# Will this change to a Trainium2 kernel pass its check?

The kernel runs 3 model parts in a row (unet, mamba780, pythia1b) on the 8 cores of one Trainium2 chip. It is written with Tile and Bass and kept as a source tree under src/, which a build step joins into one file. The check builds it, runs it in the instruction-level simulator with the race detector on, and compares the outputs with a reference. The source before the change passes.

## The change

~~~diff
--- a/src/common/consts.py
+++ b/src/common/consts.py
@@ -7,12 +7,13 @@
     ("qsel", "const", 1056, (128, 32), BF),
     ("epsc", "const", 1120, (128, 2), F32),
     ("mhalf", "const", 1152, (128, 1), F32),
-    ("spare", "const", 1216, (128, 1), F32),
+    ("spare", "const", 1216, (128, 4), F32),
     ("negmask", "const", 1376, (128, 128), BF),
     ("sel", "const", 1632, (96, 6, 128), BF),
     ("nsel", "const", 3168, (96, 6), BF),
     ("pswap", "const", 3200, (128, 128), F32),
-    ("dtap", "const", 5184, (128, 5, 4, 128), BF),
+    ("dtap", "const", 5184, (128, 3, 4, 128), BF),
+    ("btap", "const", 8256, (128, 4, 32), BF),
     ("rsel", "const", 1184, (10, 3), BF),
     ("ga", "late", 10752, (128, 128), F32),
     ("gb", "late", 11264, (128, 128), F32),
@@ -70,4 +71,5 @@
         g.memset(t[64:65, :], 1.0)
     g.memset(s.vaug[:, :, :, 64:65], 1.0)
     g.memset(s.vrow_p[:], 0.0)
+    g.memset(s.vrow_t[:, 384:512], 0.0)
 
--- a/src/common/kit.py
+++ b/src/common/kit.py
@@ -20,6 +20,8 @@
     def own(self, ap, n):
         cut = bass.ds(self.pid * n, n)
         return ap[cut] if ap.ndim == 1 else ap[:, cut]
+    def low(self):
+        return bass.ds(self.nc.s_assert_within(self.pid * 32 + 3072, 3072, 3296), 32)
     def own_row(self):
         return bass.ds(self.pid, 1)
     def shared(self, ap):
--- a/src/common/tables.py
+++ b/src/common/tables.py
@@ -1,3 +1,3 @@
-def ahead(k, function):
-    return k.nc.scalar.activation(k.s.spare[:], k.s.mhalf[:], function)
+def ahead(k, function, n=0):
+    return k.nc.scalar.activation(k.s.spare[:, n : n + 1], k.s.mhalf[:], function)
 
--- a/src/common/vectors.py
+++ b/src/common/vectors.py
@@ -8,9 +8,9 @@
     ("gamf", "const", 4480, (128, 12), F32),
     ("skipv", "const", 4544, (128, 3), F32),
     ("dtc", "const", 4576, (96, 5), F32),
-    ("vm", "const", 4608, (128, 23), F32),
+    ("vm", "const", 4608, (128, 19), F32),
     ("vp", "const", 4704, (128, 80), F32),
-    ("vrow_t", "w_pythia", 36864, (4, 640), BF),
+    ("vrow_t", "w_pythia", 36864, (4, 512), BF),
     ("vrow_p", "w_pythia", 38144, (80, 128), BF),
     ("vrow_g", "w_pythia", 38400, (3, 128), BF),
     ("vrow_h", "w_pythia", 38656, (6, 128), BF),
@@ -20,7 +20,7 @@
 ]
 UNET = ("g_r1", "b_r1", "b_c1c", "time", "g_r2", "b_r2", "b_c2c", "g_at", "b_at", "b_o")
 HEAD = dict(bq_own=0, bk_own=1, bv_own=2, bq_sh=3, bk_sh=4, bv_sh=5)
-G_O = 20
+G_O = 16
 COLS = dict(g_a=(0, 16), b_a=(16, 16), g_m=(32, 16), b_m=(48, 16), b_q=(64, 2), b_k=(66, 2), b_v=(68, 2), b_up=(70, 8), cos=(78, 1), sin=(79, 1))
 def head(s, name):
     return s.vu[:, HEAD[name] : HEAD[name] + 1]
@@ -45,17 +45,17 @@
 def mamba(k):
     s, i = k.s, k.i
     taps, g = i["mamba780_taps"][:, :], i["mamba780_g_a"]
-    return [(3, s.vrow_t, [(s.vrow_t[:, 0:384], k.own(taps, 384)), (s.vrow_t[:, 384:640], taps[:, 3072:3328])]),
+    return [(3, s.vrow_t, [(s.vrow_t[:, 0:384], k.own(taps, 384)), (s.vrow_t[:, 480:512], taps[:, k.low()])]),
             (4, s.vrow_g, [(s.vrow_g[:], i["mamba780_g_o"][:].rearrange("(r c) -> r c", c=128))]),
             (5, s.dtsrc, [(s.dtsrc[n : n + 1, :], i["mamba780_" + name][:].unsqueeze(0)) for n, name in enumerate(("dt_bias", "a_log", "skip"))]),
             (6, s.gam, [(s.gam[:, 0:10], g[0:1280].rearrange("(p c) -> p c", c=10)), (s.gam[:, 10:12], g[1280:1536].rearrange("(p c) -> p c", c=2))])]
 def turn_mamba(k):
     nc, s = k.nc, k.s
     t = nc.tensor
-    for n in range(5):
+    for n in range(4):
         t.matmul(k.bank(6, 128, 4, 4 * n), lhsT=s.vrow_t[:, 128 * n : 128 * n + 128], rhs=s.ident[0:4, 0:4], start=True, stop=True)
     t.matmul(k.bank(6, 128, 3, G_O), lhsT=s.vrow_g[:], rhs=s.ident[0:3, 0:3], start=True, stop=True)
-    nc.vector.tensor_copy(s.vm[:], k.bank(6, 128, 23))
+    nc.vector.tensor_copy(s.vm[:], k.bank(6, 128, 19))
     nc.vector.tensor_copy(s.gamf[:], s.gam[:])
     nc.vector.tensor_copy(s.dtrow[:].rearrange("r (a b) -> r a b", a=3)[:, :, 0:6], s.dtsrc[:].unsqueeze(1).broadcast_to([3, 3, 6]))
     t.matmul(k.bank(6, 96, 3, 32), lhsT=s.dtrow[:], rhs=s.ident[0:3, 0:3], start=True, stop=True)
--- a/src/loads.py
+++ b/src/loads.py
@@ -31,7 +31,9 @@
 def qkv(k):
     s, i = k.s, k.i
     u, half = i["mamba780_w_u"], [(0, 5), (5, 10)]
-    return 2, repeated(s.wdt, i["mamba780_w_dt"][:, :], [(0, 10)]) + repeated(s.wu, k.own(u[:, :], 384), half) + repeated(s.wbc, u[:, 3072:3328], half)
+    low = u[:, k.low()]
+    return 2, (repeated(s.wdt, i["mamba780_w_dt"][:, :], [(0, 10)]) + repeated(s.wu, k.own(u[:, :], 384), half)
+               + [(s.wdb, s.wdb[:, 0:10, 96:128], rows(low[0:1280], 10)), (s.wdb, s.wdb[:, 10:12, 96:128], rows(low[1280:1536], 2))])
 def scores(k):
     s, i = k.s, k.i
     return 10, repeated(s.wz, i["mamba780_w_z"][:, :], [(0, 5), (5, 10)])
--- a/src/mamba/gates.py
+++ b/src/mamba/gates.py
@@ -13,9 +13,10 @@
         nc.scalar.activation(s.gate[:, n, :], s.wtmp[:], FN.Silu).then_inc(k.act, 1)
 def grams(k):
     nc, s = k.nc, k.s
-    with k.tc.tile_critical(name="mamba_grams", done={(k.pe, 1): [s.act5[:]], (k.act, 1): [s.gt[:], *k.whole(0)]}):
+    with k.tc.tile_critical(name="mamba_grams", done={(k.pe, 1): [s.bcall[:]], (k.act, 1): [s.gt[:], *k.whole(0)]}):
         for b, at, n in PAIRS:
-            m = nc.tensor.matmul(k.bank(0, 128, n, at), lhsT=s.act5[:, 3, 128 * b : 128 * b + 128], rhs=s.act5[:, 4, T - n : T], start=True, stop=True)
+            for q in range(4):
+                m = nc.tensor.matmul(k.bank(0, 128, n, at), lhsT=s.bcall[:, q, 128 * b : 128 * b + 128], rhs=s.bcall[:, 4 + q, T - n : T], start=q == 0, stop=q == 3)
         m.then_inc(k.pe, 1)
         nc.scalar.wait_ge(k.pe, 1)
         nc.scalar.copy(s.gt[:], k.bank(0, 128, 768)).then_inc(k.act, 1)
--- a/src/mamba/intake.py
+++ b/src/mamba/intake.py
@@ -8,6 +8,7 @@
     g.memset(s.sel5[:], 0.0)
     g.affine_select(out=s.sel5[:], in_=s.sel5[:], compare_op=OP.not_equal, fill=1.0, base=0, pattern=[[-1, 5], [1, 128]], channel_multiplier=-5)
     g.memset(s.u[:, :, UH - 3 : UH], 0.0)
+    g.memset(s.ub[:, UH - 3 : UH], 0.0)
     g.memset(s.ones96[:], 1.0)
 def local_moves(k):
     nc, s = k.nc, k.s
--- a/src/mamba/plan.py
+++ b/src/mamba/plan.py
@@ -3,16 +3,16 @@
     ("wz", "w_mamba", 0, (128, 12, 384), BF),
     ("wmo", "w_mamba", 9216, (128, 24, 192), BF),
     ("wu", "w_mamba", 18432, (128, 12, 384), BF),
-    ("wbc", "w_mamba", 27648, (128, 12, 256), BF),
-    ("wdt", "w_mamba", 33792, (128, 12, 6), BF),
-    ("wdt96", "w_mamba", 33952, (128, 12, 96), BF),
+    ("wdt", "w_mamba", 33024, (128, 12, 6), BF),
+    ("wdb", "w_mamba", 33184, (128, 12, 128), BF),
     *[(f"xf{n}", "late", 2560 + 1536 * n, (128, 2, 384), BF) for n in range(5)],
     ("mgall0", "late", 0, (128, 8, 384), BF),
     ("mgall1", "late", 6144, (128, 8, 384), BF),
     ("mgall2", "w_mamba", 0, (128, 8, 384), BF),
     ("xg", "act", 0, (128, 12, 384), BF),
     ("sel5", "w_unet", 15616, (26, 5, 128), BF),
-    ("act5", "act", 10752, (128, 5, 384), BF),
+    ("act3", "act", 10752, (128, 3, 384), BF),
+    ("bcall", "w_mamba", 27648, (32, 8, 384), BF),
     ("gate", "act", 14592, (128, 3, 384), BF),
     ("rbc", "act", 16896, (128, 384), F32),
     ("parts", "act", 18432, (96, 384), BF),
@@ -21,7 +21,9 @@
     *[(f"mloc{n}", "act", 23040 + 768 * n, (128, 384), BF) for n in range(3)],
     ("xres", "act", 25344, (128, 3, 192), BF),
     *[(f"y1_{n}", "act", 26496 + 384 * n, (128, 192), BF) for n in range(3)],
-    ("u", "act", 27648, (128, 5, 400), BF),
+    ("u", "act", 27648, (128, 3, 400), BF),
+    ("ub", "act", 30048, (128, 400), BF),
+    ("bcl", "act", 30848, (32, 384), BF),
     ("sq", "act", 31648, (128, 4, 384), BF),
     ("dtv", "act", 34720, (96, 384), F32),
     ("run", "act", 36256, (96, 384), F32),
--- a/src/mamba/project.py
+++ b/src/mamba/project.py
@@ -1,30 +1,27 @@
-from src.common import stream
+from src.common import exchange, stream
 from src.common.tables import ahead
 from src.common.types import FN, OP
 from src.mamba import intake, steps
 from src.mamba.config import CHUNKS, CUT, ORDER, T, TAIL, UH
-BANK = (4, 5, 0, 1, 4)
-CONV = (2, 7, 6, 2, 7)
-READY = (13, 14, 18, 20, 23)
-SCALED = (15, 16, 17, 18, 26)
-DONE = (21, 22, 24, 25, 27)
-CONV_FREE = (0, 0, 0, 15, 16)
+BANK = (4, 5, 0)
+CONV = (2, 7, 3)
+READY = (13, 14, 18)
+SCALED = (16, 17, 18)
+DONE = (21, 22, 24)
+LOW = slice(96, 128)
 def taps(k):
-    for t in range(5):
+    s, v = k.s, k.nc.vector
+    for t in range(3):
         for j in range(4):
-            k.nc.vector.tensor_scalar(k.s.dtap[:, t, j, :], k.s.ident[:], k.s.vm[:, 4 * t + j : 4 * t + j + 1], None, OP.mult)
+            v.tensor_scalar(s.dtap[:, t, j, :], s.ident[:], s.vm[:, 4 * t + j : 4 * t + j + 1], None, OP.mult)
+    for j in range(4):
+        v.tensor_scalar(s.btap[LOW, j, :], s.ident[LOW, 96:128], s.vm[LOW, 12 + j : 13 + j], None, OP.mult)
 def tensor_engine(k):
     s, t = k.s, k.nc.tensor
     def tile(n, c, i):
-        w, at = (s.wu, 128 * n) if n < 3 else (s.wbc, 128 * (n - 3))
-        return t.matmul(k.bank(BANK[n], 128, T), lhsT=w[:, c, at : at + 128], rhs=s.xg[:, c, :], start=i == 0, stop=i == CHUNKS - 1)
-    def whole(n):
-        for i, c in enumerate(ORDER):
-            m = tile(n, c, i)
-        m.then_inc(k.pe, 1)
+        return t.matmul(k.bank(BANK[n], 128, T), lhsT=s.wu[:, c, 128 * n : 128 * n + 128], rhs=s.xg[:, c, :], start=i == 0, stop=i == CHUNKS - 1)
     def conv(n):
         t.wait_ge(k.dve, SCALED[n])
-        t.wait_ge(k.act, CONV_FREE[n])
         for j in range(4):
             m = t.matmul(k.bank(CONV[n], 128, T), lhsT=s.dtap[:, n, j, :], rhs=s.u[:, n, UH - 3 + j : UH - 3 + j + T], start=j == 0, stop=j == 3)
         m.then_inc(k.pe, 1)
@@ -32,7 +29,7 @@
         if i == 10:
             intake.repeat(k)
         t.wait_ge(k.dve, i + 1)
-        last = [tile(0, c, i), tile(1, c, i), t.matmul(k.bank(6, 96, T), lhsT=s.wdt96[:, c, :], rhs=s.xg[:, c, :], start=i == 0, stop=i == CHUNKS - 1)]
+        last = [tile(0, c, i), tile(1, c, i), t.matmul(k.bank(6, 128, T), lhsT=s.wdb[:, c, :], rhs=s.xg[:, c, :], start=i == 0, stop=i == CHUNKS - 1)]
         if i == CHUNKS - 1:
             for m in last:
                 m.then_inc(k.pe, 1)
@@ -40,61 +37,66 @@
             intake.summed(k, i - 1)
     intake.summed(k, CHUNKS - 1)
     t.wait_ge(k.act, 12)
-    whole(2)
+    for i, c in enumerate(ORDER):
+        m = tile(2, c, i)
+    m.then_inc(k.pe, 1)
     intake.spread(k)
-    whole(3)
-    conv(0), conv(1)
-    t.wait_ge(k.dve, SCALED[0])
-    whole(4)
-    conv(2), conv(3)
-    t.wait_ge(k.dve, SCALED[1])
+    t.wait_ge(k.dve, 14)
+    for j in range(4):
+        m = t.matmul(k.bank(1, 32, T), lhsT=s.btap[LOW, j, :], rhs=s.ub[LOW, UH - 3 + j : UH - 3 + j + T], start=j == 0, stop=j == 3)
+    m.then_inc(k.pe, 1)
+    conv(0)
+    t.wait_ge(k.dve, 13)
+    conv(1)
     for n in range(3):
         for i, c in enumerate(ORDER):
             m = t.matmul(k.bank(5, 128, TAIL, TAIL * n), lhsT=s.wz[:, c, 128 * n : 128 * n + 128], rhs=s.xg[:, c, CUT:T], start=i == 0, stop=i == CHUNKS - 1)
     m.then_inc(k.pe, 1)
-    conv(4)
+    t.wait_ge(k.act, 13)
+    conv(2)
 def vector_engine(k):
     s, v = k.s, k.nc.vector
-    def scaled(n):
-        v.wait_ge(k.pe, READY[n])
-        v.tensor_mul(s.u[:, n, UH : UH + T], k.bank(BANK[n], 128, T), s.rbc[:]).then_inc(k.dve, 1)
     intake.gains(k)
     intake.root(k, pe=17, dve=12)
     v.wait_ge(k.act, 13)
+    v.tensor_mul(s.ub[LOW, UH : UH + T], k.bank(6, 128, T)[LOW], s.rbc[LOW]).then_inc(k.dve, 1)
     v.tensor_mul(s.rem[:], k.bank(6, 96, T), s.rbc[0:96]).then_inc(k.dve, 1)
-    for n in range(4):
-        scaled(n)
+    for n in range(3):
+        v.wait_ge(k.pe, READY[n])
+        v.tensor_mul(s.u[:, n, UH : UH + T], k.bank(BANK[n], 128, T), s.rbc[:]).then_inc(k.dve, 1)
     steps.running_sum(k, act=14, dve=18)
-    scaled(4)
-    v.wait_ge(k.pe, 26)
+    v.wait_ge(k.pe, 23)
     v.tensor_tensor(s.gate24[:], k.bank(5, 128, 3 * TAIL).rearrange("p (n t) -> p n t", n=3), s.rbc[:, CUT:T].unsqueeze(1).broadcast_to([128, 3, TAIL]), OP.mult).then_inc(k.dve, 1)
 def scalar_engine(k):
     s, a = k.s, k.nc.scalar
     def silu(n):
         a.wait_ge(k.pe, DONE[n])
-        a.activation(s.act5[:, n, :], k.bank(CONV[n], 128, T), FN.Silu).then_inc(k.act, 1)
+        a.activation(s.act3[:, n, :], k.bank(CONV[n], 128, T), FN.Silu).then_inc(k.act, 1)
     ahead(k, FN.Softplus)
     intake.squares(k)
     a.wait_ge(k.pe, 19)
     a.copy(s.rbc[:], k.bank(3, 128, T)).then_inc(k.act, 1)
-    steps.positive(k, dve=14)
-    ahead(k, FN.Silu)
-    for n in range(4):
-        silu(n)
-    a.wait_ge(k.dve, 27)
+    steps.positive(k, dve=15)
+    ahead(k, FN.Silu, 1)
+    a.wait_ge(k.pe, 20)
+    a.activation(s.bcl[:], k.bank(1, 32, T), FN.Silu).then_inc(k.act, 1)
+    silu(0), silu(1)
+    a.wait_ge(k.dve, 26)
     a.activation(s.gate24[:], s.gate24[:], FN.Silu).then_inc(k.act, 1)
-    silu(4)
-    ahead(k, FN.Exp).then_inc(k.act, 1)
+    silu(2)
+    ahead(k, FN.Exp, 2).then_inc(k.act, 1)
 def project(k, loads):
     s = k.s
-    x = [getattr(s, f"xf{n}")[:] for n in range(5)] + [s.sel5[:]]
-    done = {(k.pe, 27): [*x, s.wu[:], s.wbc[:], s.wz[:], s.wdt96[:], s.dtap[:], s.ones[:], s.identf[:], s.u[:], s.sq[:], s.rt[:], s.xg[:], *k.whole(*range(8))],
-            (k.act, 21): [s.spare[:], s.mhalf[:], *x[:5], s.act5[:], s.gate24[:], s.dtv[:], s.sq[:], s.rbc[:], s.dtc[:], *k.whole(0, 2, 6, 7)],
-            (k.dve, 27): [*x[:5], s.xg[:], s.gamf[:], s.u[:], s.rem[:], s.run[:], s.parts[:], s.hi[:], s.rt[:], s.rbc[:], s.gate24[:], s.ones96[:], s.dtc[:], *k.whole(0, 4, 5, 6, 7)],
-            (k.pool, 1): [s.rt[:], s.mhalf[:]]}
-    with k.tc.tile_critical(name="mamba_project", done=done):
-        stream.issue(k, done, loads, [(k.dve, 10)])
-        tensor_engine(k)
-        vector_engine(k)
-        scalar_engine(k)
+    x = [getattr(s, f"xf{n}")[:] for n in range(5)]
+    with exchange.opened(k, [s.bcall[:]], 1) as cc:
+        done = {(k.pe, 24): [*x, s.sel5[:], s.wu[:], s.wz[:], s.wdb[:], s.dtap[:], s.btap[:], s.ones[:], s.identf[:], s.u[:], s.ub[:], s.sq[:], s.rt[:], s.xg[:], *k.whole(*range(8))],
+                (k.act, 15): [s.bcl[:]], (k.act, 20): [*x, s.spare[:], s.act3[:], s.gate24[:], s.dtv[:], s.sq[:], s.rbc[:], s.dtc[:], s.mhalf[:], *k.whole(0, 2, 7)],
+                (k.dve, 26): [*x, s.xg[:], s.gamf[:], s.u[:], s.ub[:], s.rem[:], s.run[:], s.parts[:], s.hi[:], s.rt[:], s.rbc[:], s.gate24[:], s.ones96[:], s.dtc[:], *k.whole(0, 4, 5, 6, 7)],
+                (k.pool, 1): [s.rt[:], s.mhalf[:]]}
+        with k.tc.tile_critical(name="mamba_project", done=done):
+            stream.issue(k, done, loads, [(k.dve, 10)])
+            tensor_engine(k)
+            vector_engine(k)
+            scalar_engine(k)
+        exchange.gather(k, cc, [(s.bcall[:], s.bcl[:], "R p f -> S p R f", None)])
 
--- a/src/mamba/ssd.py
+++ b/src/mamba/ssd.py
@@ -52,7 +52,7 @@
         v.wait_ge(k.pe, Y[2 * n + 1])
         if n:
             v.wait_ge(k.act, SQ[n - 1])
-        v.scalar_tensor_tensor(s.wtmp[:], s.act5[:, n, :], s.skipv[:, n : n + 1], k.bank(4 + n % 2, 128, T), OP.mult, OP.add).then_inc(k.dve, 1)
+        v.scalar_tensor_tensor(s.wtmp[:], s.act3[:, n, :], s.skipv[:, n : n + 1], k.bank(4 + n % 2, 128, T), OP.mult, OP.add).then_inc(k.dve, 1)
         v.wait_ge(k.dve, W[n])
         v.tensor_mul(s.wtmp[:], s.wtmp[:], s.gate[:, n, :]).then_inc(k.dve, 1)
         v.wait_ge(k.dve, W[n] + 1)
@@ -67,7 +67,7 @@
     with exchange.opened(k, [d[:] for d in dst], 4) as cc:
         inner = [s.dx[:], s.mm[:], s.wtmp[:], s.msq[:]]
         done = {(k.pe, 15): [*inner, s.sel[:], s.nsel[:], s.parts[:], s.ident[:], s.negmask[:], s.vdt[:], s.ones[:]], (k.act, 9): [*inner, *k.whole(0, 2)],
-                (k.dve, 16): [*inner, s.gt[:], s.act5[:], s.skipv[:], s.gate[:], s.vm[:], s.ssrow[:], *k.whole(4, 5, 6)]}
+                (k.dve, 16): [*inner, s.gt[:], s.act3[:], s.skipv[:], s.gate[:], s.vm[:], s.ssrow[:], *k.whole(4, 5, 6)]}
         for n in range(3):
             done[(k.dve, W[n] + 2)] = [src[n][:]]
         with k.tc.tile_critical(name="mamba_mix", done=done):
--- a/src/mamba/steps.py
+++ b/src/mamba/steps.py
@@ -2,9 +2,9 @@
 from src.mamba.config import T
 def prepare(k):
     nc, s = k.nc, k.s
-    nc.gpsimd.memset(s.wdt96[:], 0.0)
+    nc.gpsimd.memset(s.wdb[:, :, 0:96], 0.0)
     for part in range(3):
-        nc.gpsimd.tensor_copy(s.wdt96[:, :, 32 * part : 32 * part + 6], s.wdt[:])
+        nc.gpsimd.tensor_copy(s.wdb[:, :, 32 * part : 32 * part + 6], s.wdt[:])
     nc.scalar.activation(s.dtc[:, 3:4], s.dtc[:, 1:2], FN.Exp)
     nc.vector.tensor_scalar(s.dtc[:, 4:5], s.dtc[:, 3:4], -1.0, None, OP.mult)
 def positive(k, dve):
--- a/src/mamba/tail.py
+++ b/src/mamba/tail.py
@@ -6,8 +6,8 @@
 def tail(k, loads):
     nc, s = k.nc, k.s
     t, v, a = nc.tensor, nc.vector, nc.scalar
-    every = [s.parts[:], s.pexp[:], s.act5[:], s.vdt[:], s.dtt[:], s.g24[:], s.ex24[:], s.m24[:], s.q24[:], s.ones[:], s.ident[:]]
-    done = {(k.pe, 8): [*every, s.nsel[:], s.negmask[:], s.dtv[:], s.identf[:], *k.whole(0, 2, 4, 5, 6)], (k.act, 1): [s.ex24[:], *k.whole(4)],
+    every = [s.parts[:], s.pexp[:], s.act3[:], s.vdt[:], s.dtt[:], s.g24[:], s.ex24[:], s.m24[:], s.q24[:], s.ones[:], s.ident[:]]
+    done = {(k.pe, 8): [*every, s.bcall[:], s.nsel[:], s.negmask[:], s.dtv[:], s.identf[:], *k.whole(0, 2, 4, 5, 6)], (k.act, 1): [s.ex24[:], *k.whole(4)],
             (k.dve, 11): [s.mg24[:]], (k.dve, 13): [*every, s.sel[:], s.w24[:], s.gate24[:], s.skipv[:], s.vm[:], s.ss24[:], *k.whole(0, 2, 5, 6)]}
     with k.tc.tile_critical(name="mamba_tail", done=done):
         stream.issue(k, done, loads)
@@ -21,11 +21,12 @@
             m = t.matmul(k.bank(6, 128, HEADS, 8 * b), lhsT=s.dtv[0:HEADS, 128 * b : 128 * b + 128], rhs=s.identf[0:HEADS, 0:HEADS], start=True, stop=True)
         m.then_inc(k.pe, 1)
         for b in range(3):
-            m = t.matmul(k.bank(3, 128, TAIL, TAIL * b), lhsT=s.act5[:, 3, 128 * b : 128 * b + 128], rhs=s.act5[:, 4, CUT:T], start=True, stop=True)
+            for q in range(4):
+                m = t.matmul(k.bank(3, 128, TAIL, TAIL * b), lhsT=s.bcall[:, q, 128 * b : 128 * b + 128], rhs=s.bcall[:, 4 + q, CUT:T], start=q == 0, stop=q == 3)
         m.then_inc(k.pe, 1)
         for b in range(3):
             for n in range(3):
-                m = t.matmul(k.bank(b, 128, 128, 128 * n), lhsT=s.act5[:, n, 128 * b : 128 * b + 128], rhs=s.ident[:], start=True, stop=True)
+                m = t.matmul(k.bank(b, 128, 128, 128 * n), lhsT=s.act3[:, n, 128 * b : 128 * b + 128], rhs=s.ident[:], start=True, stop=True)
             m.then_inc(k.pe, 1)
         t.wait_ge(k.dve, 8)
         for h in range(HEADS):
@@ -48,7 +49,7 @@
             v.wait_ge(k.pe, 4 + b)
             v.tensor_tensor(s.vdt[:, b, :].rearrange("p (h e) -> p h e", h=HEADS), k.bank(b, 128, T).rearrange("p (h e) -> p h e", h=HEADS),
                             s.dtt[:, b, :].unsqueeze(2).broadcast_to([128, HEADS, 64]), OP.mult).then_inc(k.dve, 1)
-        v.tensor_tensor(s.w24[:], s.act5[:, 0:3, CUT:T], s.skipv[:].unsqueeze(2).broadcast_to([128, 3, TAIL]), OP.mult).then_inc(k.dve, 1)
+        v.tensor_tensor(s.w24[:], s.act3[:, :, CUT:T], s.skipv[:].unsqueeze(2).broadcast_to([128, 3, TAIL]), OP.mult).then_inc(k.dve, 1)
         v.wait_ge(k.act, 1)
         v.wait_ge(k.dve, 3)
         v.tensor_tensor(s.m24[:], s.ex24[:], s.g24[:].unsqueeze(2).broadcast_to([128, 3, HEADS, TAIL]), OP.mult).then_inc(k.dve, 1)
--- a/src/pythia/plan.py
+++ b/src/pythia/plan.py
@@ -12,8 +12,8 @@
     ("yg", "const", 5184, (24, 2048), BF),
     ("lst", "const", 9280, (24, 4, 6), F32),
     ("lmv", "const", 9376, (24, 4), F32),
-    ("hwa", "w_mamba", 33792, (128, 16, 24), F32),
-    ("ha", "w_mamba", 35328, (128, 16, 24), BF),
+    ("hwa", "w_mamba", 33184, (128, 16, 24), F32),
+    ("ha", "w_mamba", 34720, (128, 16, 24), BF),
     ("hwm", "w_unet", 32768, (128, 16, 24), F32),
     ("pn", "act", 36288, (24, 1536), BF),
     ("hm", "act", 39360, (128, 16, 24), BF),
~~~

## Review

The diff makes project.py open an exchange around mamba_project and gather bcl into bcall, a path that did not exist there before. This grep asks which file and lines define opened and gather, and which places in src use exchange, wbc, wdt96, act5 or the region w_mamba.

~~~text
$ grep -rnE 'exchange\.|def opened|def gather|wbc|wdt96|act5|w_mamba' src
src/mamba/gates.py:16:    with k.tc.tile_critical(name="mamba_grams", done={(k.pe, 1): [s.act5[:]], (k.act, 1): [s.gt[:], *k.whole(0)]}):
src/mamba/gates.py:18:            m = nc.tensor.matmul(k.bank(0, 128, n, at), lhsT=s.act5[:, 3, 128 * b : 128 * b + 128], rhs=s.act5[:, 4, T - n : T], start=True, stop=True)
src/mamba/output.py:7:    with exchange.opened(k, [s.mg24all[:], s.ss24all[:]], 2) as cc:
src/mamba/output.py:8:        exchange.gather(k, cc, [(s.mg24all[:], s.mg24[:].rearrange("p n t -> p (n t)"), "R p f -> S p R f", None), (s.ss24all[:], s.ss24[:], "R p f -> S (R p) f", None)])
src/mamba/output.py:26:    with exchange.opened(k, rows, 3) as cc:
src/mamba/output.py:43:        exchange.gather(k, cc, [(rows[tt], getattr(s, f"y1_{tt}")[:], "R p c -> S p (R c)", None) for tt in range(3)])
src/mamba/tail.py:9:    every = [s.parts[:], s.pexp[:], s.act5[:], s.vdt[:], s.dtt[:], s.g24[:], s.ex24[:], s.m24[:], s.q24[:], s.ones[:], s.ident[:]]
src/mamba/tail.py:24:            m = t.matmul(k.bank(3, 128, TAIL, TAIL * b), lhsT=s.act5[:, 3, 128 * b : 128 * b + 128], rhs=s.act5[:, 4, CUT:T], start=True, stop=True)
src/mamba/tail.py:28:                m = t.matmul(k.bank(b, 128, 128, 128 * n), lhsT=s.act5[:, n, 128 * b : 128 * b + 128], rhs=s.ident[:], start=True, stop=True)
src/mamba/tail.py:51:        v.tensor_tensor(s.w24[:], s.act5[:, 0:3, CUT:T], s.skipv[:].unsqueeze(2).broadcast_to([128, 3, TAIL]), OP.mult).then_inc(k.dve, 1)
src/mamba/project.py:19:        w, at = (s.wu, 128 * n) if n < 3 else (s.wbc, 128 * (n - 3))
src/mamba/project.py:35:        last = [tile(0, c, i), tile(1, c, i), t.matmul(k.bank(6, 96, T), lhsT=s.wdt96[:, c, :], rhs=s.xg[:, c, :], start=i == 0, stop=i == CHUNKS - 1)]
src/mamba/project.py:75:        a.activation(s.act5[:, n, :], k.bank(CONV[n], 128, T), FN.Silu).then_inc(k.act, 1)
src/mamba/project.py:91:    done = {(k.pe, 27): [*x, s.wu[:], s.wbc[:], s.wz[:], s.wdt96[:], s.dtap[:], s.ones[:], s.identf[:], s.u[:], s.sq[:], s.rt[:], s.xg[:], *k.whole(*range(8))],
src/mamba/project.py:92:            (k.act, 21): [s.spare[:], s.mhalf[:], *x[:5], s.act5[:], s.gate24[:], s.dtv[:], s.sq[:], s.rbc[:], s.dtc[:], *k.whole(0, 2, 6, 7)],
src/mamba/plan.py:3:    ("wz", "w_mamba", 0, (128, 12, 384), BF),
src/mamba/plan.py:4:    ("wmo", "w_mamba", 9216, (128, 24, 192), BF),
src/mamba/plan.py:5:    ("wu", "w_mamba", 18432, (128, 12, 384), BF),
src/mamba/plan.py:6:    ("wbc", "w_mamba", 27648, (128, 12, 256), BF),
src/mamba/plan.py:7:    ("wdt", "w_mamba", 33792, (128, 12, 6), BF),
src/mamba/plan.py:8:    ("wdt96", "w_mamba", 33952, (128, 12, 96), BF),
src/mamba/plan.py:12:    ("mgall2", "w_mamba", 0, (128, 8, 384), BF),
src/mamba/plan.py:15:    ("act5", "act", 10752, (128, 5, 384), BF),
src/mamba/steps.py:5:    nc.gpsimd.memset(s.wdt96[:], 0.0)
src/mamba/steps.py:7:        nc.gpsimd.tensor_copy(s.wdt96[:, :, 32 * part : 32 * part + 6], s.wdt[:])
src/mamba/ssd.py:55:        v.scalar_tensor_tensor(s.wtmp[:], s.act5[:, n, :], s.skipv[:, n : n + 1], k.bank(4 + n % 2, 128, T), OP.mult, OP.add).then_inc(k.dve, 1)
src/mamba/ssd.py:67:    with exchange.opened(k, [d[:] for d in dst], 4) as cc:
src/mamba/ssd.py:70:                (k.dve, 16): [*inner, s.gt[:], s.act5[:], s.skipv[:], s.gate[:], s.vm[:], s.ssrow[:], *k.whole(4, 5, 6)]}
src/mamba/ssd.py:77:        exchange.gather(k, cc, [(d[:], x[:], "R p f -> S p R f", None) for d, x in zip(dst, src)])
src/pythia/intake.py:9:    with exchange.opened(k, [dst], 1) as cc:
src/pythia/intake.py:10:        exchange.gather(k, cc, [(dst, s.y1t[:], "R p f -> S p R f", None)])
src/pythia/output.py:7:    with exchange.opened(k, [s.parts8[:]], 1) as cc:
src/pythia/output.py:19:        exchange.scatter(k, cc, [(s.parts8[:], s.part[:], "R p (S f) -> S p R f", None)])
src/pythia/output.py:24:    with exchange.opened(k, [dst], 1) as cc:
src/pythia/output.py:34:        exchange.gather(k, cc, [(dst, s.res[:], "R p f -> S p R f", None)])
src/pythia/plan.py:11:    ("val", "w_mamba", 18432, (128, 24, 256), BF),
src/pythia/plan.py:15:    ("hwa", "w_mamba", 33792, (128, 16, 24), F32),
src/pythia/plan.py:16:    ("ha", "w_mamba", 35328, (128, 16, 24), BF),
src/pythia/plan.py:20:    ("qkv", "w_mamba", 30720, (128, 6, 24), F32),
src/pythia/plan.py:21:    ("qb", "w_mamba", 31296, (128, 2, 24), BF),
(65 lines in all)
~~~

The result did not show the definitions of opened or gather as top-level lines, but it listed callers, such as ssd.py:67-77 and output.py:7-8, through exchange. This read opens src/common/exchange.py from line 1 to learn what opened waits on, which engine waits and signals, and how many exchanges one context may hold.

~~~text
$ cat -n src/common/exchange.py | sed -n '1,60p'
1	from contextlib import contextmanager
2	from src.common.types import GROUP
3	LOCAL = 3
4	@contextmanager
5	def opened(k, outs, pieces):
6	    with k.tc.collective(replica_groups=GROUP, shared_outs=outs, sems=pieces + LOCAL) as cc:
7	        yield cc
8	def exchange(k, cc, moves, form):
9	    left, incs = k.nc.gpsimd.remote_dma_broadcast_local_sem_inc, []
10	    for n, (out, in_, pattern, sizes) in enumerate(moves):
11	        mine = cc.sems[n % LOCAL - LOCAL]
12	        if n >= LOCAL:
13	            cc.wait_inc(mine, left, acquire_for_writing=[moves[n - LOCAL][1]], block_collective=True)
14	        incs.append(cc.remote_dma_broadcast_einops(out, in_, remote_sem=cc.sems[n], sizes=sizes, local_sem=mine, **{form: pattern}))
15	    for n in range(max(0, len(moves) - LOCAL), len(moves)):
16	        cc.wait_inc(cc.sems[n % LOCAL - LOCAL], left, acquire_for_writing=[moves[n][1]], block_collective=True)
17	    for n, inc in enumerate(incs):
18	        cc.wait_inc(cc.sems[n], inc, acquire=[moves[n][0]])
19	def gather(k, cc, moves):
20	    exchange(k, cc, moves, "repeat")
21	def scatter(k, cc, moves):
22	    exchange(k, cc, moves, "rearrange")
23	def channels(pieces, a, b, cols):
24	    rows = [a[32 * r : 32 * r + 32, 0:cols] for r in range(4)] + [b[:, 0:cols]]
25	    return [(pieces[r][:, :, 0:cols], rows[r], "R (p c) f -> S (R p) c f", dict(c=2, p=16)) for r in range(5)]
~~~

exchange.py:4-18 showed that opened passes bcall as shared_outs to tc.collective, and that gather broadcasts bcl with cc.remote_dma_broadcast_einops and then acquires bcall. This grep, following those names, asks where lib/concourse defines collective, the broadcast and wait_inc.

~~~text
$ grep -rnE 'def collective|shared_outs|def remote_dma_broadcast|def wait_inc|block_collective|acquire_for_writing|class Collective' lib/concourse
(library or docs, not printed)
~~~

The grep pointed to tile.py:607-671 as the description of collective, acquire, acquire_for_writing and shared_outs; the broadcast is at bass.py:811. This read of tile.py asks what orders a peer's write into bcall against earlier accesses of the same bytes, and what the source bcl needs before it is sent.

~~~text
$ cat -n lib/concourse/tile.py | sed -n '598,677p'
(library or docs, not printed)
~~~

tile.py:605-625 showed that the ready signal issues on the Pool queue. Hazard from the diff: bcall at w_mamba 27648 holds 8*384*2 = 6144 bytes, to 33792, over wdt (33024) and the first bytes of wdb (33184); the section inside the exchange still reads wdb. What comes next about readiness and shared_outs in the same docstring?

~~~text
$ cat -n lib/concourse/tile.py | sed -n '678,757p'
(library or docs, not printed)
~~~

tile.py:678-757 showed what wait_inc declares, not when bytes under bcall must be free; that stays open. plan.py:3-8 places tiles at byte offsets in regions, so this grep asks where src allocates those regions, which file orders prepare, qkv loads, project, tail and grams, and who else lies on vrow_t.

~~~text
$ grep -rnE 'TILES|alloc|sbuf_tensor|\.tile\(|project\(|prepare\(|grams\(|taps\(|turn_mamba|mamba\(|tail\(k|gates\(|loads\.[a-z_]+|"w_pythia", 3[5-8]|"w_unet", 15|"act", (2[6-9]|3[01])|"const", (8|9|12|117)' src
src/mamba/gates.py:14:def grams(k):
src/mamba/intake.py:6:def prepare(k):
src/mamba/output.py:5:def tail(k):
src/mamba/tail.py:6:def tail(k, loads):
src/mamba/project.py:12:def taps(k):
src/mamba/project.py:88:def project(k, loads):
src/mamba/plan.py:14:    ("sel5", "w_unet", 15616, (26, 5, 128), BF),
src/mamba/plan.py:23:    *[(f"y1_{n}", "act", 26496 + 384 * n, (128, 192), BF) for n in range(3)],
src/mamba/plan.py:24:    ("u", "act", 27648, (128, 5, 400), BF),
src/mamba/plan.py:25:    ("sq", "act", 31648, (128, 4, 384), BF),
src/mamba/plan.py:36:    ("g24", "act", 27648, (128, 3, 24), BF),
src/mamba/plan.py:37:    ("ex24", "act", 27808, (128, 3, 6, 24), BF),
src/mamba/plan.py:38:    ("m24", "act", 28672, (128, 3, 6, 24), BF),
src/mamba/plan.py:39:    ("w24", "act", 29536, (128, 3, 24), F32),
src/mamba/plan.py:40:    ("q24", "act", 29824, (128, 3, 24), BF),
src/mamba/plan.py:41:    ("mg24", "act", 29984, (128, 3, 24), BF),
src/mamba/plan.py:42:    ("ss24", "act", 30144, (1, 24), F32),
src/mamba/plan.py:43:    ("mg24all", "act", 30240, (128, 8, 72), BF),
src/mamba/plan.py:44:    ("ss24all", "act", 31392, (8, 24), F32),
src/mamba/plan.py:45:    ("y1t", "act", 31488, (24, 192), BF),
src/mamba/plan.py:46:    ("r24", "act", 31872, (24, 2), F32),
src/mamba/plan.py:47:    ("dx", "act", 27648, (128, 2, 768), BF),
src/mamba/plan.py:48:    ("mm", "act", 30720, (128, 2, 768), BF),
src/mamba/plan.py:52:    ("ssall", "const", 9504, (128, 8, 9), F32),
src/mamba/steps.py:3:def prepare(k):
src/pythia/plan.py:13:    ("lst", "const", 9280, (24, 4, 6), F32),
src/pythia/plan.py:14:    ("lmv", "const", 9376, (24, 4), F32),
src/pythia/plan.py:36:    ("fsum", "w_pythia", 3840, (128, 48), F32),
src/schedule.py:9:        mamba(k)
src/schedule.py:12:    stream.start(k, loads.start(k), vectors.residues(k), loads.first(k))
src/schedule.py:16:    stream.vectors(k, "unet_biases", vectors.heads(k), loads.second(k))
src/schedule.py:18:    conv.first(k, loads.conv0(k), consts.third)
src/schedule.py:19:    stream.vectors(k, "mamba_vectors", vectors.mamba(k))
src/schedule.py:21:    conv.second(k, loads.conv1(k))
src/schedule.py:23:    u_qkv.project(k, loads.qkv(k))
src/schedule.py:24:    u_at.attend(k, loads.scores(k), loads.keys(k))
src/schedule.py:25:    vectors.turn_mamba(k)
src/schedule.py:26:    steps.prepare(k)
src/schedule.py:28:    m_in.prepare(k)
src/schedule.py:30:    m_pr.taps(k)
(76 lines in all)
~~~

The grep pointed to src/schedule.py for the order (qkv at line 23, turn_mamba 25, steps.prepare 26, taps 30), but showed no allocator. Open hazards: bcall over wdt and wdb, counts of dve and act in project, vrow_t zeros, wdb over hwa. What follows project in schedule.py, and how are the tiles placed there?

~~~text
$ cat -n src/schedule.py | sed -n '1,60p'
1	from src import loads
2	from src.common import consts, stream, vectors
3	from src.mamba import gates, intake as m_in, output as m_out, project as m_pr, ssd, steps, tail as m_tail
4	from src.pythia import cache, heads, intake as p_in, output as p_out
5	from src.unet import attention as u_at, conv, intake as u_in, proj, qkv as u_qkv
6	def run(k):
7	    with k.tc.manual_schedule():
8	        unet(k)
9	        mamba(k)
10	        pythia(k)
11	def unet(k):
12	    stream.start(k, loads.start(k), vectors.residues(k), loads.first(k))
13	    consts.first(k)
14	    consts.second(k)
15	    k.read_index()
16	    stream.vectors(k, "unet_biases", vectors.heads(k), loads.second(k))
17	    u_in.intake(k)
18	    conv.first(k, loads.conv0(k), consts.third)
19	    stream.vectors(k, "mamba_vectors", vectors.mamba(k))
20	    vectors.turn_heads(k)
21	    conv.second(k, loads.conv1(k))
22	    stream.vectors(k, "pythia_vectors", vectors.pythia(k))
23	    u_qkv.project(k, loads.qkv(k))
24	    u_at.attend(k, loads.scores(k), loads.keys(k))
25	    vectors.turn_mamba(k)
26	    steps.prepare(k)
27	    vectors.turn_pythia(k)
28	    m_in.prepare(k)
29	    proj.output(k)
30	    m_pr.taps(k)
31	    cache.turn_keys(k, 0, 6, (6, 7))
32	def mamba(k):
33	    proj.send_rows(k)
34	    m_pr.project(k, loads.project(k))
35	    m_in.local_moves(k)
36	    m_tail.tail(k, loads.tail(k))
37	    gates.gate(k, 0)
38	    m_out.tail(k)
39	    p_in.receive(k)
40	    cache.turn_keys(k, 6, 12, (6, 7))
41	    gates.gate(k, 1)
42	    gates.gate(k, 2)
43	    gates.grams(k)
44	def pythia(k):
45	    p_in.norm(k, loads.norm(k))
46	    ssd.mix(k)
47	    heads.heads(k)
48	    p_in.residual(k)
49	    m_out.everything(k)
50	    p_out.down(k)
51	    p_out.finish(k)
~~~

schedule.py:30-43 showed the order project, local_moves, tail, gates, grams, all under manual_schedule at line 7; it showed no placement. Since opened precedes the reads of wdb in the diff's project, this grep in tile.py asks where the ready signal takes shared_outs and how an access of the same bytes after it is treated.

~~~text
$ grep -rnE 'shared_outs|remote_signal_ready|ready signal (waits|follows|orders)|after the ready|before the ready' lib/concourse/tile.py
(library or docs, not printed)
~~~

The grep pointed to tile.py:2329-2342 for the ordering that collective documents and to 2422-2445 for the ready signal itself. This read of 2338-2417 asks which accesses of bcall's bytes the ready signal follows, and whether later reads of overlapping bytes, wdb, hold it back.

~~~text
$ cat -n lib/concourse/tile.py | sed -n '2338,2417p'
(library or docs, not printed)
~~~

tile.py:2353-2361 showed that, except on HBM pairs, the barrier's first step carries the shared APs; the body's own reads are traced after it. bcall's rows in the diff overlap wdt and wdb if offsets are bytes of one region. This grep asks how src/common turns the plan rows into addresses and whether overlapping tiles share a tracked tensor.

~~~text
$ grep -rnE '__getattr__|setattr|[Pp]lan\b|PLAN|region|offset|tile_pool|tile_from|\.view|bitcast|w_mamba|base\b.*=|def (whole|bank|shared|own)' src/common
src/common/kit.py:15:    def bank(self, b, rows=128, cols=512, at=0):
src/common/kit.py:18:    def whole(self, *numbers):
src/common/kit.py:20:    def own(self, ap, n):
src/common/kit.py:23:    def own_row(self):
src/common/kit.py:25:    def shared(self, ap):
src/common/arena.py:6:    "w_mamba": (34560, 36256),
src/common/arena.py:20:    base = nc.sbuf_base + (-nc.sbuf_base) % 128
src/common/arena.py:23:    for name, zone, offset, shape, dtype in (row for plan in plans for row in plan):
src/common/arena.py:25:        assert offset % 32 == 0 and offset + width(shape, dtype) <= size, (name, offset, width(shape, dtype), size)
src/common/arena.py:26:        setattr(s, name, nc.alloc_sbuf_tensor_at(name, list(shape), dtype, offset=base + start + offset))
src/common/arena.py:28:def banks(nc):
src/common/consts.py:23:    nc.gpsimd.affine_select(out=t, in_=t, compare_op=OP.not_equal, fill=fill, base=-shift, pattern=[[-1, width]], channel_multiplier=1)
src/common/consts.py:31:    g.affine_select(out=by_group, in_=by_group, compare_op=OP.not_equal, fill=1.0, base=0, pattern=[[0, 4], [-1, 4], [0, 8]], channel_multiplier=1)
src/common/consts.py:50:        g.affine_select(out=s.rsel[:, n : n + 1], in_=s.rsel[:, n : n + 1], compare_op=OP.not_equal, fill=1.0, base=-row, pattern=[[0, 1]], channel_multiplier=1)
src/common/consts.py:56:    g.affine_select(out=s.negmask[:], in_=s.negmask[:], compare_op=OP.is_ge, fill=NEG, base=0, pattern=[[1, 128]], channel_multiplier=-1)
src/common/consts.py:60:        g.affine_select(out=s.sel[:], in_=s.sel[:], compare_op=OP.not_equal, fill=1.0, base=-32 * part, pattern=[[-1, 6], [0, 128]], channel_multiplier=1)
src/common/consts.py:61:        g.affine_select(out=s.nsel[:], in_=s.nsel[:], compare_op=OP.not_equal, fill=-1.0, base=-32 * part, pattern=[[-1, 6]], channel_multiplier=1)
src/common/consts.py:67:    g.affine_select(out=by_half, in_=by_half, compare_op=OP.not_equal, fill=1.0, base=0, pattern=[[-2, 3], [-1, 2], [0, 64]], channel_multiplier=1)
~~~

arena.py:6 and 20-26 answered it: offsets are bytes and each row is its own tensor at a fixed address, so bcall 27648-33792 overlaps wdb 33184-36256 and wdt on partitions 0-31. This grep asks whether the simulator judges such a peer write against a read as a race or as a foreign read.

~~~text
$ grep -rnE '[Rr]ace detect|class .*Race|data race|RaceError|uninitiali[sz]ed|another tensor|owned by|write-after-read|WAR\b|other tensor' lib/concourse/bass_interp.py
(library or docs, not printed)
~~~

The foreign-read question was not shown. Remaining hazards include the pe, dve and act counts that the diff renumbers and the banks of its sums. This read of mamba/intake.py, named by project.py, asks which increments and banks precede them.

~~~text
$ cat -n src/mamba/intake.py | sed -n '1,80p'
1	import concourse.bass as bass
2	from src.common.types import FN, OP
3	from src.mamba.config import CHUNKS, CUT, D, EPS, ORDER, OUT, T, UH
4	def chunk(s, c):
5	    return getattr(s, f"xf{c % 5}")[:, c // 5, :]
6	def prepare(k):
7	    g, s = k.nc.gpsimd, k.s
8	    g.memset(s.sel5[:], 0.0)
9	    g.affine_select(out=s.sel5[:], in_=s.sel5[:], compare_op=OP.not_equal, fill=1.0, base=0, pattern=[[-1, 5], [1, 128]], channel_multiplier=-5)
10	    g.memset(s.u[:, :, UH - 3 : UH], 0.0)
11	    g.memset(s.ones96[:], 1.0)
12	def local_moves(k):
13	    nc, s = k.nc, k.s
14	    nc.sync.dma_start(out=k.y0d[:, 1280:1536], in_=k.y0d[:, 0:256])
15	    mine = bass.ds(k.pid * OUT, OUT)
16	    nc.sync.dma_start(out=s.xres24[:], in_=k.y0d[CUT:T, mine])
17	    nc.sync.dma_start(out=s.xres[:], in_=k.y0d[0:T, mine].rearrange("(a p) c -> p a c", p=128))
18	    nc.sync.dma_start(out=k.o[0][:, :], in_=k.y0d[:, 0:1280])
19	def repeat(k):
20	    for n in range(2):
21	        for a in range(5):
22	            m = k.nc.tensor.matmul(k.bank(n, 128, T), lhsT=k.s.sel5[:, a, :], rhs=chunk(k.s, 2 * a + n)[0:26], start=a == 0, stop=a == 4)
23	        m.then_inc(k.pe, 1)
24	def gains(k):
25	    for i, c in enumerate(ORDER):
26	        if c >= 10:
27	            k.nc.vector.wait_ge(k.pe, i)
28	        k.nc.vector.tensor_scalar(k.s.xg[:, c, :], chunk(k.s, c) if c < 10 else k.bank(c - 10, 128, T), k.s.gamf[:, c : c + 1], None, OP.mult).then_inc(k.dve, 1)
29	def squares(k):
30	    for i, c in enumerate(ORDER):
31	        if i >= 4:
32	            k.nc.scalar.wait_ge(k.pe, i - 3)
33	        if c >= 10:
34	            k.nc.scalar.wait_ge(k.dve, i + 1)
35	        k.nc.scalar.activation(k.s.sq[:, i % 4, :], chunk(k.s, c) if c < 10 else k.bank(c - 10, 128, T), FN.Square).then_inc(k.act, 1)
36	def summed(k, i):
37	    k.nc.tensor.wait_ge(k.act, i + 1)
38	    for tt in range(3):
39	        m = k.nc.tensor.matmul(k.bank(7, 128, 1, tt), lhsT=k.s.sq[:, i % 4, 128 * tt : 128 * tt + 128], rhs=k.s.ones[:, 0:1], start=i == 0 and tt == 0, stop=i == CHUNKS - 1,
40	                               skip_group_check=True)
41	    m.then_inc(k.pe, 1)
42	def root(k, pe, dve):
43	    k.nc.vector.wait_ge(k.pe, pe)
44	    k.nc.vector.tensor_scalar(k.s.rt[:, 0:3], k.bank(7, 128, 3), 1.0 / D, EPS, OP.mult, OP.add).then_inc(k.dve, 1)
45	    k.nc.gpsimd.wait_ge(k.dve, dve + 1)
46	    k.nc.gpsimd.tensor_tensor(k.s.rt[:, 4:7], k.s.rt[:, 0:3], k.s.mhalf[:].broadcast_to([128, 3]), OP.pow).then_inc(k.pool, 1)
47	def spread(k):
48	    k.nc.tensor.wait_ge(k.pool, 1)
49	    for tt in range(3):
50	        m = k.nc.tensor.matmul(k.bank(3, 128, 128, 128 * tt), lhsT=k.s.rt[:, 4 + tt : 5 + tt].broadcast_to([128, 128]), rhs=k.s.identf[:], start=True, stop=True)
51	    m.then_inc(k.pe, 1)
~~~

mamba/intake.py:19-51 answered for counts: gains give dve 12, root 13, so ub is 14, rem 15, u 16-18; repeat gives pe 2, summed 12. Banks 0 and 1 are covered by act 12, bank 7 by dve 13. Still open, among others: the rows of steps, stream, loads and heads. Does the check report the bcall overlap as a data race?

## Verdict

1. B and C are now computed as 32-column shares and gathered into bcall, in an exchange opened around mamba_project. wbc was a private tile ending at 33792, where wdt began.
2. arena.py:20-26 places each row at its byte offset. bcall covers 27648 + 8*384*2 = 33792; wdb covers 33184 to 36256. They share 33184-33792 on partitions 0-31, and bcall also covers wdt.
3. project reads wdb in the bank 6 matmuls, inside the exchange. The ready signal carries bcall at opening (exchange.py:6, tile.py:2353-2354), and the opening stands ahead of the section's wdb reads. A peer may send once its bcl is ready; its barrier wait does not cover this core's later wdb reads. exchange.py:14-18 orders local sources and arrivals, not those reads.
4. Counts: dve 12 from gains, root 13, ub 14, rem 15, u 16-18. pe: repeat 2, summed 12, three projection ends, 17 in sum; then 18 tile 2, 19 spread, 20 low convolution, 21, 22, 23, 24. These match the waits. Banks 0 and 1 are closed by act 12, 7 by dve 13, 3 by act 13.
5. Open: queue order of loads, hwa's writer, vrow_t's zeros, running_sum's increments and matmul operands at partition 96; weighed lower.
6. Heaviest: the peer write to bcall against the wdb read, likely reported as a data race.

Forecast: data race.

## The check

~~~text
tile_stack_unet_mamba780_pythia1b.py: 35 modules, 1552 lines
E   concourse.bass_interp.WorkerRaceCondition: Worker process crashed during simulation: 1 (exit code 1), 2 (exit code 1), 3 (exit code 1), 4 (exit code 1), 5 (exit code 1), 6 (exit code 1), 7 (exit code 1)
E   Worker 1 raised bass_rust.RaceCondition: Multi-core race on timed_kernel/bcall_195: prior op issued by core 0, current op issued by core 7 (detected on core 0)
E   WRITE(timed_kernel/bcall_195) without proper synchronization with prior op READ(timed_kernel/wdb_183) which is core 0 PE instruction #806, but this WRITE is only synchronized with core 0 PE instructions through #779.
E   Prior Instruction I-1764 :  PE Matmult wait:S[Pool_88]>=47 out=[dt.float32@bank6_set:[[512, 128], [1, 384]]] in=[dt.bfloat16@timed_kernel/xg_192_set:[[4608, 128], [1, 384]], dt.bfloat16@timed_kernel/wdb_183_set:[[1536, 128], [1, 128]]] start_tensor_calc=True stop_tensor_calc=False tile_size=(128, 128) tile_position=(0, 0)  layer=timed_kernel
E   Current Instruction I-2039 :  PL RemoteDMABroadcastHostgenTriggerAnt wait:S[monotonic_255]>=R[Pool_monotonic_255_cnt] out=[dt.bfloat16@timed_kernel/bcall_195_set:[[3072, 32], [1, 3072]]] in=[dt.bfloat16@timed_kernel/bcl_210_set:[[384, 32], [1, 384]]] contiguous_bytes=768 remote_sem=131 remote_sem_name=collective_2_88 local_sem_update=SyncUpdate(sync_type='semaphore', id=132, ant_name='collective_3_88', update_mode='sem-add-imm', update_value=16, update_reg=None) src_stride_d=0 src_stride_i=262144 src_stride_j=0 dst_stride_s=768 dst_stride_i=262144 dst_stride_j=0 dim_i=32 dim_j=1 dst_shared=False cce=0 cce_dtype=0 replica_group_size=8 port_peer_only=False  layer=timed_kernel
E   Prior READ AP: PhysicalAccessPattern(ap=[[1536, 128], [1, 128]], offset=0, dtype=dt.bfloat16, dynamic_ap_info=None, memref='timed_kernel/wdb_183', memsetref='timed_kernel/wdb_183_set', shape_register=None, bass_ap=None)
E   Current WRITE AP: PhysicalAccessPattern(ap=[[3072, 32], [1, 384]], offset=2688, dtype=dt.bfloat16, dynamic_ap_info=None, memref='timed_kernel/bcall_195', memsetref='timed_kernel/bcall_195_set', shape_register=None, bass_ap=None)
E   Shadow view of prior READ:1324
E   Shadow view of current WRITE:1552
E   Prior Instruction Traceback:
E     File "test_sim_stack_unet_mamba780_pythia1b.py", line 1161, in test_tile_stack_unet_mamba780_pythia1b
E       _rtest()
E     File "test_sim_stack_unet_mamba780_pythia1b.py", line 867, in test_tile_stack_unet_mamba780_pythia1b
E       _ret = tile_stack_unet_mamba780_pythia1b_kernel(tc, ins, outs)
E     File "src/main.py:27, in tile_stack_unet_mamba780_pythia1b_kernel
E       schedule__run(k)
E     File "src/schedule.py:9, in schedule__run
E       schedule__mamba(k)
E     File "src/schedule.py:34, in schedule__mamba
E       mamba_project__project(k, loads__project(k))
E     File "src/mamba/project.py:98, in mamba_project__project
E       mamba_project__tensor_engine(k)
E     File "src/mamba/project.py:32, in mamba_project__tensor_engine
E       last = [tile(0, c, i), tile(1, c, i), t.matmul(k.bank(6, 128, mamba_config__T), lhsT=s.wdb[:, c, :], rhs=s.xg[:, c, :], start=i == 0, stop=i == mamba_config__CHUNKS - 1)]
E   Current Instruction Traceback:
E     File "test_sim_stack_unet_mamba780_pythia1b.py", line 1161, in test_tile_stack_unet_mamba780_pythia1b
E       _rtest()
E     File "test_sim_stack_unet_mamba780_pythia1b.py", line 867, in test_tile_stack_unet_mamba780_pythia1b
E       _ret = tile_stack_unet_mamba780_pythia1b_kernel(tc, ins, outs)
E     File "src/main.py:27, in tile_stack_unet_mamba780_pythia1b_kernel
E       schedule__run(k)
E     File "src/schedule.py:9, in schedule__run
E       schedule__mamba(k)
E     File "src/schedule.py:34, in schedule__mamba
E       mamba_project__project(k, loads__project(k))
E     File "src/mamba/project.py:101, in mamba_project__project
E       common_exchange__gather(k, cc, [(s.bcall[:], s.bcl[:], "R p f -> S p R f", None)])
E     File "src/common/exchange.py:20, in common_exchange__gather
E       common_exchange__exchange(k, cc, moves, "repeat")
E     File "src/common/exchange.py:14, in common_exchange__exchange
...
E       trigger = self.tc.nc.gpsimd.remote_dma_broadcast_einops(
E     File "concourse/bass.py", line 830, in remote_dma_broadcast_einops
E   (The other workers' errors are in this exception's `raised`, and on stderr.)
1 failed
~~~

## Finding the cause

The check reported a race of core 7's write to bcall with core 0's read of wdb from project.py:32, so the answer was yes. The cure touches when bcall's bytes are free, so this read of src/loads.py, which the diff edits, asks which loads of project, tail and norm write w_mamba bytes under bcall.

~~~text
$ cat -n src/loads.py | sed -n '1,75p'
1	def rows(src, c):
2	    return src.rearrange("(p c) n -> p c n", c=c)
3	def taps(w, src):
4	    return [(w, w[:, j], rows(src[j], 10)) for j in (1, 0, 2)]
5	def attention(k, n, own, sh):
6	    src, w = k.i["unet_w_" + n], k.s.wqkv
7	    return [(w, w[:, :, own : own + 128], rows(k.own(src[:, :], 128), 10)), (w, w[:, :, sh : sh + 64], rows(k.shared(src[:, :]), 10))]
8	def repeated(w, src, cuts):
9	    main = rows(src[0:1280], 10)
10	    return [(w, w[:, lo:hi, :], main[:, lo:hi, :]) for lo, hi in cuts] + [(w, w[:, 10:12, :], rows(src[1280:1536], 2))]
11	def by_chunk(w, src, n):
12	    chunks = src.rearrange("(c p) n -> p c n", p=128)
13	    step = chunks.shape[1] // n
14	    return [(w, w[:, step * i : step * i + step, :], chunks[:, step * i : step * i + step, :]) for i in range(n)]
15	def cache(w, src):
16	    by_position = src[:, 0].rearrange("b s e -> s b e")
17	    return [(w, w[:, b : b + 8, :], by_position[:, b : b + 8, :]) for b in (0, 8, 16)]
18	def start(k):
19	    return 0, [(k.s.xt, k.s.xt[:], k.i["unet_x"][:, :].rearrange("(a p) c -> p a c", p=128))]
20	def first(k):
21	    return 1, taps(k.s.wc1, k.i["unet_w_c1"])
22	def second(k):
23	    return 4, attention(k, "q", 0, 256)[0:1] + attention(k, "k", 128, 320)[0:1]
24	def conv0(k):
25	    return 6, taps(k.s.wc2, k.i["unet_w_c2"]) + attention(k, "q", 0, 256)[1:] + attention(k, "k", 128, 320)[1:] + attention(k, "v", 384, 512)[0:1]
26	def conv1(k):
27	    s, out = k.s, k.i["unet_w_o"]
28	    by_head = out[0:1024, :].rearrange("(r h p) n -> h p r n", h=2, p=64)
29	    return 12, (attention(k, "v", 384, 512)[1:] + [(s.wos, s.wos[:], out[1024:1280, :].rearrange("(i p) n -> p i n", p=64)), (s.wo0, s.wo0[:], by_head[0]), (s.wo1, s.wo1[:], by_head[1])]
30	                + by_chunk(k.s.pq, k.i["pythia1b_w_q"][:, :], 2))
31	def qkv(k):
32	    s, i = k.s, k.i
33	    u, half = i["mamba780_w_u"], [(0, 5), (5, 10)]
34	    low = u[:, k.low()]
35	    return 2, (repeated(s.wdt, i["mamba780_w_dt"][:, :], [(0, 10)]) + repeated(s.wu, k.own(u[:, :], 384), half)
36	               + [(s.wdb, s.wdb[:, 0:10, 96:128], rows(low[0:1280], 10)), (s.wdb, s.wdb[:, 10:12, 96:128], rows(low[1280:1536], 2))])
37	def scores(k):
38	    s, i = k.s, k.i
39	    return 10, repeated(s.wz, i["mamba780_w_z"][:, :], [(0, 5), (5, 10)])
40	def keys(k):
41	    return 13, cache(k.s.kn, k.i["pythia1b_k_past"])
42	def project(k):
43	    return 7, by_chunk(k.s.wmo, k.i["mamba780_w_o"][:, :], 3) + by_chunk(k.s.pup, k.i["pythia1b_w_up"][:, :], 8)
44	def tail(k):
45	    return 2, by_chunk(k.s.pk, k.i["pythia1b_w_k"][:, :], 2) + by_chunk(k.s.pv, k.i["pythia1b_w_v"][:, :], 2)
46	def norm(k):
47	    return 6, cache(k.s.val, k.i["pythia1b_v_past"]) + by_chunk(k.s.po, k.i["pythia1b_w_o"][:, :], 2) + by_chunk(k.s.pdown, k.i["pythia1b_w_down"][:, :], 8)
~~~

The race names bcall and wdb, and the diff moves hwa onto the same bytes. Following those names, this grep asks where src uses hwa, ha, val, qkv tiles, bcall, bcl and stream.issue, so that the life of bcall's bytes after project can be placed in order.

~~~text
$ grep -rnE 's\.(hwa|ha|val|qkv|qb|bcall|bcl|wdb)\b|stream\.issue|def issue' src
src/mamba/gates.py:16:    with k.tc.tile_critical(name="mamba_grams", done={(k.pe, 1): [s.bcall[:]], (k.act, 1): [s.gt[:], *k.whole(0)]}):
src/mamba/gates.py:19:                m = nc.tensor.matmul(k.bank(0, 128, n, at), lhsT=s.bcall[:, q, 128 * b : 128 * b + 128], rhs=s.bcall[:, 4 + q, T - n : T], start=q == 0, stop=q == 3)
src/mamba/tail.py:10:    done = {(k.pe, 8): [*every, s.bcall[:], s.nsel[:], s.negmask[:], s.dtv[:], s.identf[:], *k.whole(0, 2, 4, 5, 6)], (k.act, 1): [s.ex24[:], *k.whole(4)],
src/mamba/tail.py:13:        stream.issue(k, done, loads)
src/mamba/tail.py:25:                m = t.matmul(k.bank(3, 128, TAIL, TAIL * b), lhsT=s.bcall[:, q, 128 * b : 128 * b + 128], rhs=s.bcall[:, 4 + q, CUT:T], start=q == 0, stop=q == 3)
src/mamba/project.py:32:        last = [tile(0, c, i), tile(1, c, i), t.matmul(k.bank(6, 128, T), lhsT=s.wdb[:, c, :], rhs=s.xg[:, c, :], start=i == 0, stop=i == CHUNKS - 1)]
src/mamba/project.py:82:    a.activation(s.bcl[:], k.bank(1, 32, T), FN.Silu).then_inc(k.act, 1)
src/mamba/project.py:91:    with exchange.opened(k, [s.bcall[:]], 1) as cc:
src/mamba/project.py:92:        done = {(k.pe, 24): [*x, s.sel5[:], s.wu[:], s.wz[:], s.wdb[:], s.dtap[:], s.btap[:], s.ones[:], s.identf[:], s.u[:], s.ub[:], s.sq[:], s.rt[:], s.xg[:], *k.whole(*range(8))],
src/mamba/project.py:93:                (k.act, 15): [s.bcl[:]], (k.act, 20): [*x, s.spare[:], s.act3[:], s.gate24[:], s.dtv[:], s.sq[:], s.rbc[:], s.dtc[:], s.mhalf[:], *k.whole(0, 2, 7)],
src/mamba/project.py:97:            stream.issue(k, done, loads, [(k.dve, 10)])
src/mamba/project.py:101:        exchange.gather(k, cc, [(s.bcall[:], s.bcl[:], "R p f -> S p R f", None)])
src/mamba/steps.py:5:    nc.gpsimd.memset(s.wdb[:, :, 0:96], 0.0)
src/mamba/steps.py:7:        nc.gpsimd.tensor_copy(s.wdb[:, :, 32 * part : 32 * part + 6], s.wdt[:])
src/pythia/intake.py:14:    used = [s.yg[:], s.lst[:], s.lmv[:], s.pn[:], s.hwa[:], s.hwm[:], s.vp[:]]
src/pythia/intake.py:15:    done = {(k.pe, 1): [s.pn[:], s.ident[:]], (k.dve, 10): [s.ha[:]], (k.dve, 14): [s.hm[:], *used, *k.whole(5)], (k.pool, 1): [s.lmv[:], s.mhalf[:]]}
src/pythia/intake.py:17:        stream.issue(k, done, loads, [(k.dve, 1)])
src/pythia/intake.py:36:        for n, (dst, hw, g, b) in enumerate(((s.ha, s.hwa, "g_a", "b_a"), (s.hm, s.hwm, "g_m", "b_m"))):
src/pythia/heads.py:10:            m = t.matmul(k.bank(6, 128, B, B * n), lhsT=w[:, c, 128 * e : 128 * e + 128], rhs=s.ha[:, c, :], start=c == 0, stop=c == CHUNKS - 1)
src/pythia/heads.py:21:    t.matmul(k.bank(5, 128, 2 * B).rearrange("p (n b) -> p n b", b=B), lhsT=s.pswap[:], rhs=s.qkv[:, 0:4:2, :], start=True, stop=True).then_inc(k.pe, 1)
src/pythia/heads.py:29:            m = t.matmul(k.bank(5, 128, 1, b), lhsT=s.kt[:, e, b, :], rhs=s.qb[:, e, b : b + 1], start=e == 0, stop=e == 1)
src/pythia/heads.py:44:            m = t.matmul(k.bank(6, 128, 1, B * e + b), lhsT=s.val[:, b, 128 * e : 128 * e + 128], rhs=s.ptk[:, b : b + 1], start=True, stop=True)
src/pythia/heads.py:50:    turned = s.qkv[:, 0:4:2, :]
src/pythia/heads.py:55:    biased(s.qkv[:, 0:4, :], 6, 0, 4, bq)
src/pythia/heads.py:61:    v.tensor_scalar(s.qb[:], s.qkv[:, 0:2, :], SCALE, None, OP.mult).then_inc(k.dve, 1)
src/pythia/heads.py:62:    v.scalar_tensor_tensor(s.prod[:], s.qkv[:, 0:2, :], SCALE, s.qkv[:, 2:4, :], OP.mult, OP.mult).then_inc(k.dve, 1)
src/pythia/heads.py:64:    biased(s.qkv[:, 4:6, :], 6, 4, 2, bq + 4)
src/pythia/heads.py:77:    v.tensor_tensor(s.mixf[:], s.qkv[:, 4:6, :], k.bank(5, 128, B, 32).unsqueeze(1).broadcast_to([128, 2, B]), OP.mult).then_inc(k.dve, 1)
src/pythia/heads.py:84:    inner = [s.qkv[:], s.qb[:], s.prod[:], s.st[:], s.pp[:], s.dg[:], s.ptk[:], s.ident[:]]
src/pythia/heads.py:85:    done = {(k.pe, 3): [s.pq[:], s.pk[:], s.pv[:], s.ha[:]], (k.pe, 7): [s.pup[:], s.hm[:]],
src/pythia/heads.py:86:            (k.pe, 9): [s.pswap[:], s.identf[:], s.ones[:], s.onesf[:], s.kt[:], s.val[:], *inner, *k.whole(5)],
src/schedule.py:23:    u_qkv.project(k, loads.qkv(k))
src/common/stream.py:3:def issue(k, done, loads, gate=()):
src/unet/conv.py:52:            stream.issue(k, done, loads, [(k.pe, 3)])
src/unet/attention.py:100:            stream.issue(k, done, loads, [(k.pe, 3)])
src/unet/attention.py:101:            stream.issue(k, done, behind, [(k.pe, 16)])
src/unet/qkv.py:14:        stream.issue(k, done, loads, [(k.pe, 1)])
src/loads.py:36:               + [(s.wdb, s.wdb[:, 0:10, 96:128], rows(low[0:1280], 10)), (s.wdb, s.wdb[:, 10:12, 96:128], rows(low[1280:1536], 2))])
src/loads.py:47:    return 6, cache(k.s.val, k.i["pythia1b_v_past"]) + by_chunk(k.s.po, k.i["pythia1b_w_o"][:, :], 2) + by_chunk(k.s.pdown, k.i["pythia1b_w_down"][:, :], 8)
~~~

loads.py showed that project loads wmo and pup, tail loads pk and pv, and norm loads val, whose bytes reach 30720 but which is issued after grams. The patch should open the exchange behind the critical section, so this read of src/common/stream.py, printed as the home of issue, asks how loads and done interact.

~~~text
$ cat -n src/common/stream.py | sed -n '1,40p'
1	SLOTS = 16
2	DEPTH = 3
3	def issue(k, done, loads, gate=()):
4	    first, units = loads
5	    for sem, value in gate:
6	        k.nc.sync.wait_ge(sem, value)
7	    for n, (tensor, dst, src) in enumerate(units):
8	        if n >= DEPTH:
9	            k.nc.sync.wait_ge(k.ring[(first + n - DEPTH) % SLOTS], 16)
10	        k.nc.sync.dma_start(out=dst, in_=src).then_inc(k.ring[(first + n) % SLOTS], 16)
11	        done[(k.ring[(first + n) % SLOTS], 16)] = [tensor[:]]
12	def together(k, done, slot, tensor, parts, queue):
13	    for dst, src in parts:
14	        queue.dma_start(out=dst, in_=src).then_inc(k.small[slot], 16)
15	    done[(k.small[slot], 16 * len(parts))] = [tensor[:]]
16	def vectors(k, name, loads, more=(0, [])):
17	    done = {}
18	    with k.tc.tile_critical(name=name, done=done):
19	        issue(k, done, more)
20	        for slot, tensor, parts in loads:
21	            together(k, done, slot, tensor, parts, k.nc.sync)
22	def start(k, x, first, weights):
23	    done = {}
24	    with k.tc.tile_critical(name="first_loads", done=done):
25	        issue(k, done, x)
26	        for slot, tensor, parts in first:
27	            together(k, done, slot, tensor, parts, k.nc.scalar)
28	        issue(k, done, weights, [(k.small[slot], 16 * len(parts))])
~~~

The patch would add an early entry for wdb to done, beside the entry of bcl at act 15. This grep, from the tile_critical call in project.py, asks where tile.py defines tile_critical and documents what a done entry releases and when.

~~~text
$ grep -rnE 'def tile_critical|\bdone\b' lib/concourse/tile.py
(library or docs, not printed)
~~~

stream.py:10-11 showed that done takes several keys per critical section, each a semaphore with a value; the grep in tile.py did not show tile_critical. This read of project.py asks at which pe value the last matmul that reads wdb counts, and how the exchange block stands around the section.

~~~text
$ cat -n src/mamba/project.py | sed -n '20,99p'
20	    s, t = k.s, k.nc.tensor
21	    def tile(n, c, i):
22	        return t.matmul(k.bank(BANK[n], 128, T), lhsT=s.wu[:, c, 128 * n : 128 * n + 128], rhs=s.xg[:, c, :], start=i == 0, stop=i == CHUNKS - 1)
23	    def conv(n):
24	        t.wait_ge(k.dve, SCALED[n])
25	        for j in range(4):
26	            m = t.matmul(k.bank(CONV[n], 128, T), lhsT=s.dtap[:, n, j, :], rhs=s.u[:, n, UH - 3 + j : UH - 3 + j + T], start=j == 0, stop=j == 3)
27	        m.then_inc(k.pe, 1)
28	    for i, c in enumerate(ORDER):
29	        if i == 10:
30	            intake.repeat(k)
31	        t.wait_ge(k.dve, i + 1)
32	        last = [tile(0, c, i), tile(1, c, i), t.matmul(k.bank(6, 128, T), lhsT=s.wdb[:, c, :], rhs=s.xg[:, c, :], start=i == 0, stop=i == CHUNKS - 1)]
33	        if i == CHUNKS - 1:
34	            for m in last:
35	                m.then_inc(k.pe, 1)
36	        if i:
37	            intake.summed(k, i - 1)
38	    intake.summed(k, CHUNKS - 1)
39	    t.wait_ge(k.act, 12)
40	    for i, c in enumerate(ORDER):
41	        m = tile(2, c, i)
42	    m.then_inc(k.pe, 1)
43	    intake.spread(k)
44	    t.wait_ge(k.dve, 14)
45	    for j in range(4):
46	        m = t.matmul(k.bank(1, 32, T), lhsT=s.btap[LOW, j, :], rhs=s.ub[LOW, UH - 3 + j : UH - 3 + j + T], start=j == 0, stop=j == 3)
47	    m.then_inc(k.pe, 1)
48	    conv(0)
49	    t.wait_ge(k.dve, 13)
50	    conv(1)
51	    for n in range(3):
52	        for i, c in enumerate(ORDER):
53	            m = t.matmul(k.bank(5, 128, TAIL, TAIL * n), lhsT=s.wz[:, c, 128 * n : 128 * n + 128], rhs=s.xg[:, c, CUT:T], start=i == 0, stop=i == CHUNKS - 1)
54	    m.then_inc(k.pe, 1)
55	    t.wait_ge(k.act, 13)
56	    conv(2)
57	def vector_engine(k):
58	    s, v = k.s, k.nc.vector
59	    intake.gains(k)
60	    intake.root(k, pe=17, dve=12)
61	    v.wait_ge(k.act, 13)
62	    v.tensor_mul(s.ub[LOW, UH : UH + T], k.bank(6, 128, T)[LOW], s.rbc[LOW]).then_inc(k.dve, 1)
63	    v.tensor_mul(s.rem[:], k.bank(6, 96, T), s.rbc[0:96]).then_inc(k.dve, 1)
64	    for n in range(3):
65	        v.wait_ge(k.pe, READY[n])
66	        v.tensor_mul(s.u[:, n, UH : UH + T], k.bank(BANK[n], 128, T), s.rbc[:]).then_inc(k.dve, 1)
67	    steps.running_sum(k, act=14, dve=18)
68	    v.wait_ge(k.pe, 23)
69	    v.tensor_tensor(s.gate24[:], k.bank(5, 128, 3 * TAIL).rearrange("p (n t) -> p n t", n=3), s.rbc[:, CUT:T].unsqueeze(1).broadcast_to([128, 3, TAIL]), OP.mult).then_inc(k.dve, 1)
70	def scalar_engine(k):
71	    s, a = k.s, k.nc.scalar
72	    def silu(n):
73	        a.wait_ge(k.pe, DONE[n])
74	        a.activation(s.act3[:, n, :], k.bank(CONV[n], 128, T), FN.Silu).then_inc(k.act, 1)
75	    ahead(k, FN.Softplus)
76	    intake.squares(k)
77	    a.wait_ge(k.pe, 19)
78	    a.copy(s.rbc[:], k.bank(3, 128, T)).then_inc(k.act, 1)
79	    steps.positive(k, dve=15)
80	    ahead(k, FN.Silu, 1)
81	    a.wait_ge(k.pe, 20)
82	    a.activation(s.bcl[:], k.bank(1, 32, T), FN.Silu).then_inc(k.act, 1)
83	    silu(0), silu(1)
84	    a.wait_ge(k.dve, 26)
85	    a.activation(s.gate24[:], s.gate24[:], FN.Silu).then_inc(k.act, 1)
86	    silu(2)
87	    ahead(k, FN.Exp, 2).then_inc(k.act, 1)
88	def project(k, loads):
89	    s = k.s
90	    x = [getattr(s, f"xf{n}")[:] for n in range(5)]
91	    with exchange.opened(k, [s.bcall[:]], 1) as cc:
92	        done = {(k.pe, 24): [*x, s.sel5[:], s.wu[:], s.wz[:], s.wdb[:], s.dtap[:], s.btap[:], s.ones[:], s.identf[:], s.u[:], s.ub[:], s.sq[:], s.rt[:], s.xg[:], *k.whole(*range(8))],
93	                (k.act, 15): [s.bcl[:]], (k.act, 20): [*x, s.spare[:], s.act3[:], s.gate24[:], s.dtv[:], s.sq[:], s.rbc[:], s.dtc[:], s.mhalf[:], *k.whole(0, 2, 7)],
94	                (k.dve, 26): [*x, s.xg[:], s.gamf[:], s.u[:], s.ub[:], s.rem[:], s.run[:], s.parts[:], s.hi[:], s.rt[:], s.rbc[:], s.gate24[:], s.ones96[:], s.dtc[:], *k.whole(0, 4, 5, 6, 7)],
95	                (k.pool, 1): [s.rt[:], s.mhalf[:]]}
96	        with k.tc.tile_critical(name="mamba_project", done=done):
97	            stream.issue(k, done, loads, [(k.dve, 10)])
98	            tensor_engine(k)
99	            vector_engine(k)
~~~

project.py:28-38 answered it: repeat gives pe 2, summed 0 to 9 give 12, so the last reads give 13, 14 and 15, and the wdb matmul is 15. Line 91 opens the exchange ahead of the section. Does opening it behind the section, with wdb released at pe 15, pass the check?

The message names core 7's broadcast into bcall (exchange.py:14, from project.py:101) against core 0's read of wdb by the bank 6 matmul at project.py:32. plan.py puts bcall at 27648 to 33792 and wdb at 33184 to 36256, so they share bytes on partitions 0-31. The change opens the exchange at project.py:91, before the section that reads wdb. The ready signal, which carries bcall, therefore orders core 0 only up to PE instruction 779, while the read is 806, and core 7 may send once its own bcl is ready. Opening the exchange behind the section makes the ready signal follow the wdb reads. The last of them is pe 15 (2 repeat, 10 summed, then 13, 14, 15), so wdb is released there rather than at 24.

~~~diff
--- a/src/mamba/project.py
+++ b/src/mamba/project.py
@@ -88,15 +88,15 @@
 def project(k, loads):
     s = k.s
     x = [getattr(s, f"xf{n}")[:] for n in range(5)]
+    done = {(k.pe, 15): [s.wdb[:]], (k.pe, 24): [*x, s.sel5[:], s.wu[:], s.wz[:], s.dtap[:], s.btap[:], s.ones[:], s.identf[:], s.u[:], s.ub[:], s.sq[:], s.rt[:], s.xg[:], *k.whole(*range(8))],
+            (k.act, 15): [s.bcl[:]], (k.act, 20): [*x, s.spare[:], s.act3[:], s.gate24[:], s.dtv[:], s.sq[:], s.rbc[:], s.dtc[:], s.mhalf[:], *k.whole(0, 2, 7)],
+            (k.dve, 26): [*x, s.xg[:], s.gamf[:], s.u[:], s.ub[:], s.rem[:], s.run[:], s.parts[:], s.hi[:], s.rt[:], s.rbc[:], s.gate24[:], s.ones96[:], s.dtc[:], *k.whole(0, 4, 5, 6, 7)],
+            (k.pool, 1): [s.rt[:], s.mhalf[:]]}
+    with k.tc.tile_critical(name="mamba_project", done=done):
+        stream.issue(k, done, loads, [(k.dve, 10)])
+        tensor_engine(k)
+        vector_engine(k)
+        scalar_engine(k)
     with exchange.opened(k, [s.bcall[:]], 1) as cc:
-        done = {(k.pe, 24): [*x, s.sel5[:], s.wu[:], s.wz[:], s.wdb[:], s.dtap[:], s.btap[:], s.ones[:], s.identf[:], s.u[:], s.ub[:], s.sq[:], s.rt[:], s.xg[:], *k.whole(*range(8))],
-                (k.act, 15): [s.bcl[:]], (k.act, 20): [*x, s.spare[:], s.act3[:], s.gate24[:], s.dtv[:], s.sq[:], s.rbc[:], s.dtc[:], s.mhalf[:], *k.whole(0, 2, 7)],
-                (k.dve, 26): [*x, s.xg[:], s.gamf[:], s.u[:], s.ub[:], s.rem[:], s.run[:], s.parts[:], s.hi[:], s.rt[:], s.rbc[:], s.gate24[:], s.ones96[:], s.dtc[:], *k.whole(0, 4, 5, 6, 7)],
-                (k.pool, 1): [s.rt[:], s.mhalf[:]]}
-        with k.tc.tile_critical(name="mamba_project", done=done):
-            stream.issue(k, done, loads, [(k.dve, 10)])
-            tensor_engine(k)
-            vector_engine(k)
-            scalar_engine(k)
         exchange.gather(k, cc, [(s.bcall[:], s.bcl[:], "R p f -> S p R f", None)])
 
~~~

The race of bcall against wdb goes away, because the ready signal now follows the wdb release at pe 15 on each core. The check likely passes; the remaining risk is a later use of the shifted bytes, such as hwa or val, that was not followed to its end.

~~~text
tile_stack_unet_mamba780_pythia1b.py: 35 modules, 1552 lines
Relative error of output 0 in the simulator: 3.061e-03
Relative error of output 1 in the simulator: 4.607e-03
Relative error of output 2 in the simulator: 5.397e-03
1 passed
~~~

The fix was run again with one part left out at a time (lines of the changed kernel):
- src/mamba/project.py:91: needed; without it: E   concourse.bass_interp.WorkerFailure: Worker process crashed during simulation: 1 (exit code 1), 2 (exit code 1), 3 (exit code 1), 4 (exit code 1), 5 (exit code 1), 6 (exit code 1), 7 (exit code 1)
- src/mamba/project.py:92: needed; without it: E   concourse.bass_interp.WorkerRaceCondition: Worker process crashed during simulation: 1 (exit code 1), 2 (exit code 1), 3 (exit code 1), 4 (exit code 1), 5 (exit code 1), 6 (exit code 1), 7 (exit c

## Why

In src/mamba/plan.py, bcall takes bytes 27648 to 33792 of w_mamba and wdb takes 33184 to 36256, so they overlap on partitions 0-31. The change opened the exchange for bcall before the mamba_project section, whose bank 6 matmuls read wdb. The failing run reported a RaceCondition: core 7's broadcast into bcall against core 0's wdb read at PE instruction 806, with synchronization only through 779. The version that passed opens the exchange after the section and lists wdb in done at pe 15 instead of 24; the runs do not isolate the move from that entry. In these runs, opening the exchange ahead of reads lying under its landing tile raced and opening it behind them held, whereas before the change project.py had no exchange and wbc ended where wdt began.

Read before the verdict: src/common/exchange.py:1-60, lib/concourse/tile.py:598-677, lib/concourse/tile.py:678-757, src/schedule.py:1-60, lib/concourse/tile.py:2338-2417, src/mamba/intake.py:1-80.
